# Will this change to a Trainium2 kernel pass its check?

The kernel runs 3 model parts in a row (nomic, lumina, bloom560) on the 8 cores of one Trainium2 chip. It is written with Tile and Bass and kept as a source tree under src/, which a build step joins into one file. The check builds it, runs it in the instruction-level simulator with the race detector on, and compares the outputs with a reference. The source before the change passes.

## The change

~~~diff
--- a/src/common/attention.py
+++ b/src/common/attention.py
@@ -1,6 +1,5 @@
 from typing import Any, Callable, NamedTuple
 from src.common.kinds import ACT, ALU, AX, BF, EXP_SET, F32, P
-LEAD = 1
 WARM = 4
 class Block(NamedTuple):
     q: Any
@@ -62,84 +61,88 @@
         slot, ps = self.next_st()
         for t in range(n):
             last = nc.tensor.matmul(ps[64:65, t * P : (t + 1) * P], low[:, t : t + 1], self.consts.ident, start=True, stop=True)
-        turned = self.free["low", i % 2] = pipe.mark("tensor", last)
+        self.turned = self.free["low", i % 2] = pipe.mark("tensor", last)
+        self.turned_at = slot
+    def copy_rows(self, b):
+        nc, pipe, slot = self.nc, self.pipe, self.turned_at
         engine = "vector" if self.single else "scalar"
         copy = nc.vector.tensor_copy if self.single else nc.scalar.copy
-        pipe.wait(engine, turned)
-        self.ready = self.free["st", slot] = pipe.mark(engine, copy(b.q[64:65, b.q0 : b.q0 + b.w], ps[64:65, : b.w]))
+        pipe.wait(engine, self.turned)
+        self.ready = self.free["st", slot] = pipe.mark(engine, copy(b.q[64:65, b.q0 : b.q0 + b.w], self.st[slot][64:65, : b.w]))
     def next_st(self):
         slot = self.n_st % 2
         self.n_st += 1
         self.pipe.wait("tensor", self.free.get(("st", slot)))
         return slot, self.st[slot]
-    def block(self, i, blocks, units):
-        nc, pipe, tiles, b = self.nc, self.pipe, self.nk // P, blocks[i]
-        mix, prob, slots = self.mix[i % 2], self.prob[i % 2], []
-        mine, later = units.get(i + 1, []), units.get(i + 2, [])
-        def scores(t):
-            slot, ps = self.next_st()
-            pipe.wait("tensor", self.ready)
-            one = nc.tensor.matmul(ps[:, : b.w], b.k[:, t * P : (t + 1) * P], b.q[:, b.q0 : b.q0 + b.w], start=True, stop=True)
-            slots.append((slot, pipe.mark("tensor", one)))
-        def take(these, n):
-            for _ in range(min(n, len(these))):
-                these.pop(0)()
-        def due(t):
-            n, steps = len(mine) + sum(taken), tiles - 2
-            return min(n, -(-(t + 1) * n // steps)) - sum(taken)
-        taken = []
-        scores(0)
-        scores(1)
-        for t in range(tiles):
-            slot, done = slots[t]
-            pipe.wait("scalar", done, self.free.get(("prob", i % 2)) if t == 0 else None)
-            made = pipe.mark("scalar", nc.scalar.activation(prob[:, t, : b.w], self.st[slot][:, : b.w], ACT.Exp, scale=self.scale))
-            self.free["st", slot] = made
-            if t == 1 and i:
-                self.inverse(i - 1, blocks[i - 1])
-            if t == 3 and i:
-                self.store(i - 1, blocks[i - 1])
-            if t == tiles - 1 and i + 1 < len(blocks):
-                self.rows(i + 1, blocks[i + 1])
-            if t + 2 < tiles:
-                scores(t + 2)
+    def scores_t(self, b, t):
+        slot, ps = self.next_st()
+        self.pipe.wait("tensor", self.ready)
+        one = self.nc.tensor.matmul(ps[:, : b.w], b.k[:, t * P : (t + 1) * P], b.q[:, b.q0 : b.q0 + b.w], start=True, stop=True)
+        self.waiting.append((slot, self.pipe.mark("tensor", one)))
+    def step(self, i, b, t, tiles):
+        nc, pipe, (slot, done) = self.nc, self.pipe, self.waiting.pop(0)
+        mix, prob = self.mix[i % 2], self.prob[i % 2]
+        pipe.wait("scalar", done, self.free.get(("prob", i % 2)) if t == 0 else None)
+        made = pipe.mark("scalar", nc.scalar.activation(prob[:, t, : b.w], self.st[slot][:, : b.w], ACT.Exp, scale=self.scale))
+        self.free["st", slot] = made
+        def add():
             pipe.wait("tensor", made, self.free.get(("mix", i % 2)) if t == 0 else None)
             last = nc.tensor.matmul(mix[:, : b.w], b.v(t), prob[:, t, : b.w], start=t == 0, stop=t == tiles - 1)
-            n = due(t)
-            take(mine, n)
-            taken.append(n)
-        self.free["prob", i % 2] = pipe.mark("tensor", last)
-        take(later, LEAD)
-    def inverse(self, i, b):
-        nc, pipe = self.nc, self.pipe
-        good, sums = halves(b.top)
+            if t == tiles - 1:
+                self.free["prob", i % 2] = pipe.mark("tensor", last)
+        return add
+    def end(self, i, b, part):
+        nc, pipe, (good, sums) = self.nc, self.pipe, halves(b.top)
         mix, inv = self.mix[i % 2], self.inv[i % 2]
-        pipe.wait("scalar", self.free["prob", i % 2], self.free.get(("inv", i % 2)))
-        pipe.wait("scalar", pipe.mark("scalar", nc.scalar.activation(inv[good, : b.w], mix[sums, : b.w], ACT.Ln)))
-        self.inverted = pipe.mark("scalar", nc.scalar.activation(inv[good, : b.w], inv[good, : b.w], ACT.Exp, scale=-1.0))
-    def store(self, i, b):
-        good, _ = halves(b.top)
-        self.pipe.wait("vector", self.inverted)
-        last = self.pipe.mark("vector", b.store(self.nc.vector, self.mix[i % 2][good, : b.w], self.inv[i % 2][good, : b.w]))
-        self.free["mix", i % 2] = self.free["inv", i % 2] = last
-        self.stored[id(b.home)] = (b.home, last)
+        if part == 0:
+            pipe.wait("scalar", self.free["prob", i % 2], self.free.get(("inv", i % 2)))
+            self.inverted = pipe.mark("scalar", nc.scalar.activation(inv[good, : b.w], mix[sums, : b.w], ACT.Ln))
+        elif part == 1:
+            pipe.wait("scalar", self.inverted)
+            self.inverted = pipe.mark("scalar", nc.scalar.activation(inv[good, : b.w], inv[good, : b.w], ACT.Exp, scale=-1.0))
+        else:
+            pipe.wait("vector", self.inverted)
+            last = pipe.mark("vector", b.store(nc.vector, mix[good, : b.w], inv[good, : b.w]))
+            self.free["mix", i % 2] = self.free["inv", i % 2] = last
+            self.stored[id(b.home)] = (b.home, last)
     def run(self, blocks, beside=()):
         self.nc.scalar.preload_act_table_set(EXP_SET)
         for _ in range(WARM):
             self.nc.tensor.matmul(self.mix[1][:], self.consts.ident, self.consts.low[:].rearrange("p m n -> p (m n)"), start=True, stop=True)
-        units = {i: self.score_units(i, b) for i, b in enumerate(blocks)}
-        first, beside = units.pop(0), list(beside)
+        tiles, turn_at, self.waiting = self.nk // P, self.nk // P // 2, []
+        first, beside = self.score_units(0, blocks[0]), list(beside)
         for n, unit in enumerate(first):
             unit()
             while len(beside) > (len(first) - 1 - n) // 2:
                 beside.pop(0)()
+        plan = []
+        for i in range(1, len(blocks)):
+            units = self.score_units(i, blocks[i])
+            last = tiles * (i - 1) + turn_at - 2
+            plan += [(last - (len(units) - 1 - n) * tiles // len(units), unit) for n, unit in enumerate(units)]
+        def take(g):
+            while plan and plan[0][0] <= g:
+                plan.pop(0)[1]()
         self.rows(0, blocks[0])
-        for _ in range(min(LEAD, len(units[1]))):
-            units[1].pop(0)()
-        for i in range(len(blocks)):
-            self.block(i, blocks, units)
-        self.inverse(i, blocks[i])
-        self.store(i, blocks[i])
+        self.copy_rows(blocks[0])
+        take(-1)
+        steps = [(i, b, t) for i, b in enumerate(blocks) for t in range(tiles)]
+        for _, b, t in steps[:2]:
+            self.scores_t(b, t)
+        for g, (i, b, t) in enumerate(steps):
+            add = self.step(i, b, t, tiles)
+            if i and t in (0, 2, 3):
+                self.end(i - 1, blocks[i - 1], (0, 2, 3).index(t))
+            if t == turn_at + 1 and i + 1 < len(blocks):
+                self.copy_rows(blocks[i + 1])
+            if g + 2 < len(steps):
+                self.scores_t(*steps[g + 2][1:])
+            add()
+            take(g)
+            if t == turn_at and i + 1 < len(blocks):
+                self.rows(i + 1, blocks[i + 1])
+        for part in range(3):
+            self.end(i, b, part)
 def bufs(make, tag, nk, chunk, first, last):
     out = [make(f"{tag}_prob{i}", nk // P * 1024, first, last) for i in range(2)]
     out += [make(f"{tag}_inv{i}", 2048, first, last) for i in range(2)]
--- a/src/common/rope.py
+++ b/src/common/rope.py
@@ -29,12 +29,13 @@
                 self.nc.tensor.transpose(ps[:, r, :], self.wide[i][:, r0 + r, :], self.consts.ident)
             (copy or self.nc.vector.tensor_copy)(home[:, :, r0 : r0 + step], ps[:].rearrange("q r p -> q p r"))
         return self.tables[i]
-def turn(nc, arena, consts_turn, tag, raw, cos, sin, n):
+def turn(nc, arena, consts, tag, raw, cos, sin, n):
     ps = arena.bank("turn", [P, n])
-    nc.tensor.matmul(ps[:], consts_turn, raw, start=True, stop=True)
     a = arena.tile(tag + "_ta", [P, 512], BF, bufs=2)
     b = arena.tile(tag + "_tb", [P, 512], BF, bufs=2)
     nc.vector.tensor_tensor(a[:, :n], raw, cos, ALU.mult)
-    nc.vector.tensor_tensor(b[:, :n], ps[:], sin, ALU.mult)
-    return a[:, :n], b[:, :n]
+    nc.vector.tensor_tensor(b[:, :n], raw, sin, ALU.mult)
+    nc.tensor.matmul(ps[:], consts.ident, a[:, :n], start=True, stop=False)
+    nc.tensor.matmul(ps[:], consts.turn_half, b[:, :n], start=False, stop=True)
+    return ps
 
--- a/src/nomic/inputs.py
+++ b/src/nomic/inputs.py
@@ -7,12 +7,12 @@
     tiles = []
     for t in range(0, TILES, 2):
         pair = arena.tile(f"n_x{t}", [P, 2, DIM], BF)
-        stream.load(pair, [(pair[:], src[:, t : t + 2, :])], "scalar" if t % 4 else "sync")
+        stream.load(pair, [(pair[:], src[:, t : t + 2, :])])
         tiles += [pair[:, 0, :], pair[:, 1, :]]
     return tiles
 def load_heads(arena, stream, ins, keys):
     tiles = [arena.tile(f"n_w{k}", [P, CHUNKS, 192], BF) for k in keys]
-    return [stream.load(w, [(w[:], ins[f"nomic_w_{k}"].rearrange("(p c) n -> p c n", p=P))], "scalar") for k, w in zip(keys, tiles)]
+    return [stream.load(w, [(w[:], ins[f"nomic_w_{k}"].rearrange("(p c) n -> p c n", p=P))]) for k, w in zip(keys, tiles)]
 def turn_x(nc, arena, consts, tiles, xt, t):
     ps = arena.bank("xt", [P, CHUNKS, P], BF)
     for c in range(CHUNKS):
@@ -30,7 +30,7 @@
     nc.gpsimd.dma_start(out=rest[:], in_=x[bass.ds(pid * REST, REST), :])
     return main, rest
 def load_tables(arena, stream, ins):
-    return rope.load_tables(arena, stream, "n", ins["nomic_cos"], ins["nomic_sin"], TOKENS, "scalar")
+    return rope.load_tables(arena, stream, "n", ins["nomic_cos"], ins["nomic_sin"], TOKENS)
 def load_columns(nc, arena, ins):
     return vectors.Columns(nc, arena, "n_vec", [(k, ins["nomic_" + k]) for k in ("g_a", "b_a")])
 def load_rows(nc, arena, ins):
--- a/src/nomic/qkv.py
+++ b/src/nomic/qkv.py
@@ -30,11 +30,10 @@
         nc, (n0, w) = self.nc, SPANS[n]
         span = slice(n0, n0 + w)
         raw = self.raw[which, n][:, :w]
-        a, b = rope.turn(nc, self.arena, self.consts.turn_half, "n", raw, self.cos[:, span], self.sin[:, span], w)
+        ps = rope.turn(nc, self.arena, self.consts, "n", raw, self.cos[:, span], self.sin[:, span], w)
         homes = [x[0:64, span] for x in self.k] if which else [self.q[0][0:64, span], self.both[64:128, span]]
         for h, home in enumerate(homes):
-            rows = slice(64 * h, 64 * h + 64)
-            nc.vector.tensor_tensor(home, a[rows], b[rows], ALU.add)
+            nc.scalar.copy(home, ps[64 * h : 64 * h + 64])
     def shared_half(self):
         nc, high = self.nc, slice(64, 128)
         for at, lo, hi, n in ((128, 256, 768, 512), (0, 0, 128, 128)):
@@ -61,20 +60,18 @@
         def pick():
             for i in range(2):
                 nc.vector.tensor_scalar(self.pick[:, i, :], self.consts.ident, self.consts.mask[:, i : i + 1], None, ALU.mult)
-        side = {0: (lambda: select(0),), 3: (lambda: select(1),), 4: (pick,), 5: (lambda: select(2),)}
+        side = {0: (lambda: select(0),), 1: (lambda: select(1), lambda: base.widen(0)), 2: (lambda: base.widen(1), lambda: select(2)), 5: (pick,)}
         units = [(which, n) for which in (0, 1) for n in range(len(SPANS))]
         for u in range(len(units) + 2):
             for step in side.get(u, ()):
                 step()
             if u < len(units):
                 self.project(*units[u])
-            if u == 0:
-                base.widen(0)
+            if u == 1:
                 self.cos = base.turn(0, "tab")
-            if u == 1:
-                base.widen(1)
+                self.consts.finish()
+            if u == 2:
                 self.sin = base.turn(1, "tab")
-                self.consts.finish()
             if u == len(units):
                 self.shared_half()
             if u >= 2:
~~~

## Review

The diff rewrites the loop of src/common/attention.py: scores, exponentials, row turns and stores now run in one global sequence. This look starts at that file, named in the first hunk, and asks which tiles, PSUM banks and free marks the class holds, and what score_units and rows write.

~~~text
$ cat -n src/common/attention.py | sed -n '1,80p'
1	from typing import Any, Callable, NamedTuple
2	from src.common.kinds import ACT, ALU, AX, BF, EXP_SET, F32, P
3	LEAD = 1
4	WARM = 4
5	class Block(NamedTuple):
6	    q: Any
7	    k: Any
8	    v: Callable
9	    q0: int
10	    w: int
11	    top: bool
12	    store: Callable
13	    home: Any = None
14	def halves(top):
15	    low, high = slice(0, 64), slice(64, 128)
16	    return (low, high) if top else (high, low)
17	class Attention:
18	    def __init__(self, arena, pipe, consts, tag, nk, chunk, scale):
19	        self.nc, self.pipe, self.consts, self.nk, self.chunk, self.scale = arena.nc, pipe, consts, nk, chunk, scale
20	        self.score = [arena.bank(f"score{i}", [P, 1024]) for i in range(2)]
21	        self.st = [arena.bank(f"st{i}", [P, 512]) for i in range(2)]
22	        self.mix = [arena.bank(f"mix{i}", [P, 512]) for i in range(2)]
23	        self.prob = [arena.tile(f"{tag}_prob{i}", [P, nk // P, 512], BF) for i in range(2)]
24	        self.inv = [arena.tile(f"{tag}_inv{i}", [P, 512], F32) for i in range(2)]
25	        self.single = nk == chunk
26	        self.neg = None if self.single else arena.tile(tag + "_neg", [P, 2, nk // chunk, 4], F32)
27	        self.low = arena.tile(tag + "_low", [P, 2, 4], BF)
28	        self.free = {}
29	        self.n_score = self.n_st = 0
30	        self.stored = {}
31	    def tiles(self):
32	        all3 = ("tensor", "vector", "scalar")
33	        out = [(t, ("tensor", "vector")) for t in self.score] + [(t, ("tensor", "scalar")) for t in self.prob]
34	        out += [(t, all3) for t in self.st]
35	        out += [(t, all3) for t in self.mix] + [(t, ("vector", "scalar")) for t in self.inv]
36	        out += [] if self.single else [(self.neg, ("vector",))]
37	        return out + [(self.low, ("tensor", "vector")), (self.consts.low, ("tensor",))]
38	    def score_units(self, i, b):
39	        def unit(t, c):
40	            slot = self.n_score % 2
41	            self.n_score += 1
42	            ps = self.score[slot]
43	            self.pipe.wait("tensor", self.free.get(("score", slot)))
44	            for j in range(0, self.chunk, 512):
45	                n, k0 = min(512, self.chunk - j), c * self.chunk + j
46	                last = self.nc.tensor.matmul(
47	                    ps[:, j : j + n], b.q[:, b.q0 + t * P : b.q0 + (t + 1) * P], b.k[:, k0 : k0 + n], start=True, stop=True
48	                )
49	            self.pipe.wait("vector", self.pipe.mark("tensor", last), self.free.get(("low", i % 2)) if self.single else None)
50	            out = self.low[:, i % 2, t : t + 1] if self.single else self.neg[:, i % 2, c, t : t + 1]
51	            best = self.nc.vector.reduce_max(out, ps[:, : self.chunk], AX.X, negate=True)
52	            self.free["score", slot] = self.maxima = self.pipe.mark("vector", best)
53	        return [lambda t=t, c=c: unit(t, c) for c in range(self.nk // self.chunk) for t in range(b.w // P)]
54	    def rows(self, i, b):
55	        nc, pipe, n = self.nc, self.pipe, b.w // P
56	        low, made = self.low[:, i % 2, :n], self.maxima
57	        if not self.single:
58	            neg = self.neg[:, i % 2]
59	            pipe.wait("vector", made, self.free.get(("low", i % 2)))
60	            made = pipe.mark("vector", nc.vector.tensor_tensor(low, neg[:, 0, :n], neg[:, 1, :n], ALU.min))
61	        pipe.wait("tensor", made)
62	        slot, ps = self.next_st()
63	        for t in range(n):
64	            last = nc.tensor.matmul(ps[64:65, t * P : (t + 1) * P], low[:, t : t + 1], self.consts.ident, start=True, stop=True)
65	        turned = self.free["low", i % 2] = pipe.mark("tensor", last)
66	        engine = "vector" if self.single else "scalar"
67	        copy = nc.vector.tensor_copy if self.single else nc.scalar.copy
68	        pipe.wait(engine, turned)
69	        self.ready = self.free["st", slot] = pipe.mark(engine, copy(b.q[64:65, b.q0 : b.q0 + b.w], ps[64:65, : b.w]))
70	    def next_st(self):
71	        slot = self.n_st % 2
72	        self.n_st += 1
73	        self.pipe.wait("tensor", self.free.get(("st", slot)))
74	        return slot, self.st[slot]
75	    def block(self, i, blocks, units):
76	        nc, pipe, tiles, b = self.nc, self.pipe, self.nk // P, blocks[i]
77	        mix, prob, slots = self.mix[i % 2], self.prob[i % 2], []
78	        mine, later = units.get(i + 1, []), units.get(i + 2, [])
79	        def scores(t):
80	            slot, ps = self.next_st()
~~~

Lines 54-74 show rows drawing its bank from next_st, which alternates two slots and waits on the last recorded free mark. Hazards from the diff: rows(i+1) now runs mid-block with two score tiles pending; copy_rows is later; the turn bank accumulates. Where are banks placed and the names st and turn declared?

~~~text
$ grep -rnE 'def bank|def mark|def wait|\.bank\(|BANK|n_st|\.rows\(|Attention\(' src
src/bloom560/inputs.py:56:        ps = arena.bank("b_vec", [P, 1])
src/bloom560/mlp.py:7:    ps = arena.bank("bq", [P, CHUNKS, TOKENS])
src/bloom560/mlp.py:20:    ps = arena.bank("bs", [P, HID_TILES, TOKENS])
src/bloom560/mlp.py:28:    ps = arena.bank("bq", [P, CHUNKS, TOKENS])
src/bloom560/mlp.py:40:    nat = arena.bank("bt", [TOKENS, CHUNKS, P], BF)
src/bloom560/cache.py:19:            ps = self.arena.bank(bank, [P, PARTS, P], BF)
src/bloom560/attend.py:11:    ps = arena.bank("bq", [P, 2, TOKENS])
src/bloom560/attend.py:14:    pv = arena.bank("bv", [TOKENS, P])
src/bloom560/attend.py:34:    past, new = arena.bank("bs", [P, PAST]), arena.bank("bn", [P, 1])
src/bloom560/attend.py:46:    pt = arena.bank("bt", [P, PARTS, P], BF)
src/bloom560/attend.py:56:    pnt = arena.bank("bn", [TOKENS, P], BF)
src/bloom560/attend.py:59:    mix = arena.bank("bm", [P, HEADS, 64])
src/bloom560/attend.py:68:    turned = arena.bank("bv", [P, TOKENS])
src/schedule.py:2:from src.banks import BANKS, STAGES
src/schedule.py:45:        arena = Arena(tc, sbuf, psum, BUFS, BANKS, STAGES)
src/schedule.py:76:        ps, ps_rest = arena.bank("acc6", [P, 1024]), arena.bank("r_acc", [n_config.REST, 1024])
src/schedule.py:93:        acc = arena.bank("acc6", [P, 1024])
src/banks.py:4:BANKS = {
src/common/transpose.py:6:        ps = arena.bank(bank, [P, 6, n], BF)
src/common/norm.py:14:            self.nc.vector.bn_stats(self.parts[:, self.at, :], x[:, n0 : n0 + self.group])
src/common/norm.py:33:    total = arena.bank("stat", [P, n])
src/common/norm.py:42:    var = arena.bank("stat", [P, n])
src/common/arena.py:3:from src.common.kinds import BANK, F32
src/common/arena.py:43:    def bank(self, name, shape, dtype=F32):
src/common/arena.py:45:        return self._psum.tile(list(shape), dtype, name=name, tag=f"{name}_{size}", bufs=slots, offset=first * BANK)
src/common/pipe.py:11:    def mark(self, engine, inst):
src/common/pipe.py:15:    def wait(self, engine, *marks):
src/common/kinds.py:9:BANK = 2048
src/common/project.py:12:    ps = arena.bank(bank, [128, 512])
src/common/rope.py:27:            ps = self.arena.bank(bank, [P, step, P], BF)
src/common/rope.py:33:    ps = arena.bank("turn", [P, n])
src/common/vectors.py:20:        ps = self.arena.bank(bank, [P, total], BF)
src/common/attention.py:20:        self.score = [arena.bank(f"score{i}", [P, 1024]) for i in range(2)]
src/common/attention.py:21:        self.st = [arena.bank(f"st{i}", [P, 512]) for i in range(2)]
src/common/attention.py:22:        self.mix = [arena.bank(f"mix{i}", [P, 512]) for i in range(2)]
src/common/attention.py:29:        self.n_score = self.n_st = 0
src/common/attention.py:71:        slot = self.n_st % 2
src/common/attention.py:72:        self.n_st += 1
src/common/attention.py:103:                self.rows(i + 1, blocks[i + 1])
src/common/attention.py:136:        self.rows(0, blocks[0])
(63 lines in all)
~~~

Banks come from src/banks.py through src/common/arena.py line 45, and marks from src/common/pipe.py. next_st, at lines 71 and 72, is the counter that both scores and rows advance. This look asks where st0, st1, turn and tab lie and how many slots each has.

~~~text
$ cat -n src/banks.py | sed -n '1,60p'
1	from src.common.arena import Banks
2	STAGES = ["n.in", "n.qkv", "n.att", "n.mix", "n.ffn", "n.ffn2", "n.ln2", "l.in", "n.rest", "l.qkv", "l.att", "l.mix", "l.ffn",
3	          "l.out", "b.in", "b.att", "b.mix", "b.ffn"]
4	BANKS = {
5	    "xt": Banks(0, 1, 4), "tab": Banks(6, 1, 2), "qk": Banks(2, 1, 2), "turn": Banks(4, 1, 2), "vec": Banks(6, 1, 1), "mod": Banks(7, 1, 1),
6	    **{f"{key}{i}": Banks(at, 1, 1) for key, places in (("ms", (0, 1)), ("qk", (2, 3, 6, 7)), ("turn", (4, 5)))
7	       for i, at in enumerate(places)},
8	    "score0": Banks(0, 2, 1), "score1": Banks(2, 2, 1), "st0": Banks(4, 1, 1), "st1": Banks(5, 1, 1),
9	    "mix0": Banks(6, 1, 1), "mix1": Banks(7, 1, 1),
10	    "acc6": Banks(0, 2, 1), "r_acc": Banks(2, 2, 1), "turned": Banks(6, 1, 1), "l_turned": Banks(6, 1, 2), "n_glu": Banks(4, 1, 2),
11	    "r_glu0": Banks(2, 1, 1), "r_glu1": Banks(3, 1, 1), "r_glu2": Banks(4, 1, 1),
12	    "mix_out0": Banks(0, 1, 1), "mix_out1": Banks(1, 1, 1), "mix_out2": Banks(2, 1, 1),
13	    "acc": Banks(0, 3, 1), "acc_other": Banks(3, 3, 1), "glu": Banks(6, 1, 2), "glu2": Banks(3, 1, 1), "glu3": Banks(4, 1, 1),
14	    "kt": Banks(3, 1, 2), "kt2": Banks(0, 1, 2), "b_vec": Banks(0, 1, 1), "bq": Banks(0, 1, 1), "bv": Banks(1, 1, 1), "bs": Banks(2, 1, 1), "bn": Banks(3, 1, 1),
15	    "bt": Banks(4, 1, 1), "bm": Banks(5, 1, 1), "stat": Banks(6, 1, 2),
16	}
~~~

The counter found at src/common/attention.py lines 70-74 advances for scores and rows alike, so the marks decide the order. This look at src/common/pipe.py, which the grep pointed to, asks what a mark is and whether a wait on a stale mark orders anything newer.

~~~text
$ cat -n src/common/pipe.py | sed -n '1,60p'
1	ENGINES = ("tensor", "vector", "scalar")
2	class Pipe:
3	    def __init__(self, tc, name):
4	        self.nc = tc.nc
5	        self.sems = {e: tc.alloc_semaphore(f"{name}_{e}") for e in ENGINES}
6	        self.begin()
7	    def begin(self):
8	        self.count = dict.fromkeys(ENGINES, 0)
9	        self.seen = {e: dict.fromkeys(ENGINES, 0) for e in ENGINES}
10	        self.done = {}
11	    def mark(self, engine, inst):
12	        inst.then_inc(self.sems[engine], 1)
13	        self.count[engine] += 1
14	        return engine, self.count[engine]
15	    def wait(self, engine, *marks):
16	        for mark in marks:
17	            if mark is not None and self.seen[engine][mark[0]] < mark[1]:
18	                getattr(self.nc, engine).wait_ge(self.sems[mark[0]], mark[1])
19	                self.seen[engine][mark[0]] = mark[1]
20	    def close(self, tiles, early=()):
21	        for engine in ENGINES:
22	            mine = [tile[:] for tile, engines in tiles if engine in engines]
23	            if self.count[engine]:
24	                self.done[(self.sems[engine], self.count[engine])] = mine
25	        for tile, (engine, count) in early:
26	            self.done.setdefault((self.sems[engine], count), []).append(tile[:])
~~~

src/banks.py lines 8-9 put st0 in bank 4 and st1 in bank 5, score0 and score1 in 0-3, mix in 6-7. A mark is a count, and Pipe.wait skips counts already seen, so a stale mark orders nothing newer. Which order did the old block keep in src/common/attention.py between rows, scores and the exponentials?

~~~text
$ cat -n src/common/attention.py | sed -n '75,154p'
75	    def block(self, i, blocks, units):
76	        nc, pipe, tiles, b = self.nc, self.pipe, self.nk // P, blocks[i]
77	        mix, prob, slots = self.mix[i % 2], self.prob[i % 2], []
78	        mine, later = units.get(i + 1, []), units.get(i + 2, [])
79	        def scores(t):
80	            slot, ps = self.next_st()
81	            pipe.wait("tensor", self.ready)
82	            one = nc.tensor.matmul(ps[:, : b.w], b.k[:, t * P : (t + 1) * P], b.q[:, b.q0 : b.q0 + b.w], start=True, stop=True)
83	            slots.append((slot, pipe.mark("tensor", one)))
84	        def take(these, n):
85	            for _ in range(min(n, len(these))):
86	                these.pop(0)()
87	        def due(t):
88	            n, steps = len(mine) + sum(taken), tiles - 2
89	            return min(n, -(-(t + 1) * n // steps)) - sum(taken)
90	        taken = []
91	        scores(0)
92	        scores(1)
93	        for t in range(tiles):
94	            slot, done = slots[t]
95	            pipe.wait("scalar", done, self.free.get(("prob", i % 2)) if t == 0 else None)
96	            made = pipe.mark("scalar", nc.scalar.activation(prob[:, t, : b.w], self.st[slot][:, : b.w], ACT.Exp, scale=self.scale))
97	            self.free["st", slot] = made
98	            if t == 1 and i:
99	                self.inverse(i - 1, blocks[i - 1])
100	            if t == 3 and i:
101	                self.store(i - 1, blocks[i - 1])
102	            if t == tiles - 1 and i + 1 < len(blocks):
103	                self.rows(i + 1, blocks[i + 1])
104	            if t + 2 < tiles:
105	                scores(t + 2)
106	            pipe.wait("tensor", made, self.free.get(("mix", i % 2)) if t == 0 else None)
107	            last = nc.tensor.matmul(mix[:, : b.w], b.v(t), prob[:, t, : b.w], start=t == 0, stop=t == tiles - 1)
108	            n = due(t)
109	            take(mine, n)
110	            taken.append(n)
111	        self.free["prob", i % 2] = pipe.mark("tensor", last)
112	        take(later, LEAD)
113	    def inverse(self, i, b):
114	        nc, pipe = self.nc, self.pipe
115	        good, sums = halves(b.top)
116	        mix, inv = self.mix[i % 2], self.inv[i % 2]
117	        pipe.wait("scalar", self.free["prob", i % 2], self.free.get(("inv", i % 2)))
118	        pipe.wait("scalar", pipe.mark("scalar", nc.scalar.activation(inv[good, : b.w], mix[sums, : b.w], ACT.Ln)))
119	        self.inverted = pipe.mark("scalar", nc.scalar.activation(inv[good, : b.w], inv[good, : b.w], ACT.Exp, scale=-1.0))
120	    def store(self, i, b):
121	        good, _ = halves(b.top)
122	        self.pipe.wait("vector", self.inverted)
123	        last = self.pipe.mark("vector", b.store(self.nc.vector, self.mix[i % 2][good, : b.w], self.inv[i % 2][good, : b.w]))
124	        self.free["mix", i % 2] = self.free["inv", i % 2] = last
125	        self.stored[id(b.home)] = (b.home, last)
126	    def run(self, blocks, beside=()):
127	        self.nc.scalar.preload_act_table_set(EXP_SET)
128	        for _ in range(WARM):
129	            self.nc.tensor.matmul(self.mix[1][:], self.consts.ident, self.consts.low[:].rearrange("p m n -> p (m n)"), start=True, stop=True)
130	        units = {i: self.score_units(i, b) for i, b in enumerate(blocks)}
131	        first, beside = units.pop(0), list(beside)
132	        for n, unit in enumerate(first):
133	            unit()
134	            while len(beside) > (len(first) - 1 - n) // 2:
135	                beside.pop(0)()
136	        self.rows(0, blocks[0])
137	        for _ in range(min(LEAD, len(units[1]))):
138	            units[1].pop(0)()
139	        for i in range(len(blocks)):
140	            self.block(i, blocks, units)
141	        self.inverse(i, blocks[i])
142	        self.store(i, blocks[i])
143	def bufs(make, tag, nk, chunk, first, last):
144	    out = [make(f"{tag}_prob{i}", nk // P * 1024, first, last) for i in range(2)]
145	    out += [make(f"{tag}_inv{i}", 2048, first, last) for i in range(2)]
146	    out += [] if nk == chunk else [make(tag + "_neg", 8 * (nk // chunk) * 4, first, last)]
147	    return out + [make(tag + "_low", 16, first, last)]
~~~

Line 102 placed rows at the last tile, when lines 96-97 had exponentiated both slots; the diff places it at turn_at with tiles g+1 and g+2 unread. The other hunks remain open: who calls rope.turn and consts.finish, and where is attention run?

~~~text
$ grep -rnE 'rope\.turn|turn_half|def finish|finish\(\)|def load\(|LEAD|inverse\(|\.run\(|\.block\(|Attention\(|attention\.|consts\.mask|widen\(|SPANS|\bCHUNK\b' src
src/bloom560/inputs.py:38:    def load(self, stream, ins):
src/schedule.py:65:        heads.run(tiles, raw, tables)
src/schedule.py:94:        glu.run(nc, arena, "n", "n_glu", x1t[:].unsqueeze(1), blocks, len(blocks), [(acc, slice(0, n_config.MAIN), 1)], n_config.DIM, hooks=hooks)
src/schedule.py:116:            q, k, v = heads.run(tc)
src/schedule.py:128:        x2, both = l_mix.run(nc, arena, consts, total, gate_a, y, ahead.scale_m, ahead.mod)
src/schedule.py:136:        def finish_rest():
src/common/stream.py:10:    def load(self, tile, parts, queue="sync"):
src/common/stream.py:35:    def load(self, n=None):
src/common/consts.py:33:        self.ident, self.turn_half, self.turn_pair, self.head_mean = (low[:, i, :] for i in range(4))
src/common/consts.py:42:    def finish(self):
src/common/rope.py:14:    def widen(self, i, h=None):
src/common/attention.py:3:LEAD = 1
src/common/attention.py:99:                self.inverse(i - 1, blocks[i - 1])
src/common/attention.py:112:        take(later, LEAD)
src/common/attention.py:113:    def inverse(self, i, b):
src/common/attention.py:137:        for _ in range(min(LEAD, len(units[1]))):
src/common/attention.py:140:            self.block(i, blocks, units)
src/common/attention.py:141:        self.inverse(i, blocks[i])
src/nomic/inputs.py:23:    nc.vector.tensor_scalar(own, raw[:, :, 0:64], consts.mask[:, 0:1], None, ALU.mult)
src/nomic/inputs.py:24:    nc.vector.scalar_tensor_tensor(own, raw[:, :, 64:128], consts.mask[:, 1:2], own, ALU.mult, ALU.add)
src/nomic/plan.py:27:    *attention.bufs(Buf, "n", TOKENS, KEY_CHUNK, "n.att", "n.att"),
src/nomic/rest.py:41:    def finish(self, rows):
src/nomic/attend.py:26:    att = Attention(arena, pipe, consts, "n", TOKENS, KEY_CHUNK, SCALE)
src/nomic/attend.py:28:    both = [Block(q[1], k[1], lambda t: v[:, t, 1, :], q0, w, False, _shared_store(send[1], q0, consts.mask), send[1]) for q0, w in SHARED_BLOCKS]
src/nomic/attend.py:31:        att.run(own + both, [lambda g=g: heads.values(att, g) for g in range(-(-TILES // 4))])
src/nomic/attend.py:32:        pipe.close(att.tiles() + [(v, ("tensor", "scalar")), (consts.mask, ("vector",)), *[(x, ("tensor", "scalar")) for x in q],
src/nomic/qkv.py:5:SPANS = ((0, 512), (512, 512), (1024, 256))
src/nomic/qkv.py:24:        nc, (n0, w) = self.nc, SPANS[n]
src/nomic/qkv.py:30:        nc, (n0, w) = self.nc, SPANS[n]
src/nomic/qkv.py:33:        a, b = rope.turn(nc, self.arena, self.consts.turn_half, "n", raw, self.cos[:, span], self.sin[:, span], w)
src/nomic/qkv.py:63:                nc.vector.tensor_scalar(self.pick[:, i, :], self.consts.ident, self.consts.mask[:, i : i + 1], None, ALU.mult)
src/nomic/qkv.py:65:        units = [(which, n) for which in (0, 1) for n in range(len(SPANS))]
src/nomic/qkv.py:72:                base.widen(0)
src/nomic/qkv.py:75:                base.widen(1)
src/nomic/qkv.py:77:                self.consts.finish()
src/build.py:158:def load(name):
src/lumina/tables.py:5:def load(arena, stream, ins):
src/lumina/tables.py:29:        steps = [lambda i=i, h=h: self.base.widen(i, h) for i in range(2) for h in range(2)]
src/lumina/mlp.py:9:    glu.run(nc, arena, "l", "glu", both[:], blocks, HID_CORE // glu.WIDE, [(other, OTHER, 1), (own, OWN, LAG)], DIM,
src/lumina/plan.py:38:    *attention.bufs(Buf, "l", TOKENS, TOKENS, "l.att", "l.att"),
(43 lines in all)
~~~

The grep listed 40 of 43 lines; in them rope.turn is called at src/nomic/qkv.py line 33, and src/nomic/attend.py lines 26-32 run the attention. Lumina callers were not shown. This look asks how many blocks nomic runs, which q and k tiles they use, and how the pipe section closes.

~~~text
$ cat -n src/nomic/attend.py | sed -n '1,50p'
1	from src.common import exchange
2	from src.common.attention import Attention, Block, halves
3	from src.common.kinds import ALU, BF, P
4	from src.nomic.config import BLOCK, KEY_CHUNK, MAIN, QUERY_BLOCKS, REST, SCALE, SHARED_BLOCKS, TILES, TOKENS
5	def _own_store(send, q0, w):
6	    n = REST if q0 < 256 else MAIN
7	    if q0 < 256:
8	        out = send[:, q0 // REST : (q0 + w) // REST, MAIN:BLOCK]
9	    else:
10	        out = send[:, (q0 - 256) // MAIN : (q0 - 256 + w) // MAIN, 0:MAIN]
11	    cut = lambda x: x.rearrange("p (s n) -> p s n", n=n)
12	    return lambda vector, mix, inv: vector.tensor_tensor(out, cut(mix), cut(inv), ALU.mult)
13	def _shared_store(send, q0, mask):
14	    n, cols = (REST, slice(MAIN, BLOCK)) if q0 == 0 else (MAIN, slice(0, MAIN))
15	    good, _ = halves(False)
16	    cut = lambda x: x.rearrange("p (s n) -> p s n", n=n)
17	    def store(vector, mix, inv):
18	        for half in range(2):
19	            out, keep = send[good, 4 * half : 4 * half + 4, cols], mask[good, half : half + 1]
20	            last = vector.scalar_tensor_tensor(out, cut(mix), keep, cut(inv), ALU.mult, ALU.mult)
21	        return last
22	    return store
23	def attend(nc, tc, arena, pipe, consts, heads):
24	    q, k, v = heads.q, heads.k, heads.v
25	    send = [arena.tile("n_send0", [64, 8, BLOCK], BF), arena.tile("n_send1", [P, 8, BLOCK], BF)]
26	    att = Attention(arena, pipe, consts, "n", TOKENS, KEY_CHUNK, SCALE)
27	    own = [Block(q[0], k[0], lambda t: v[:, t, 0, :], q0, w, True, _own_store(send[0], q0, w), send[0]) for q0, w in QUERY_BLOCKS]
28	    both = [Block(q[1], k[1], lambda t: v[:, t, 1, :], q0, w, False, _shared_store(send[1], q0, consts.mask), send[1]) for q0, w in SHARED_BLOCKS]
29	    pipe.begin()
30	    with tc.tile_critical(name="n_att", done=pipe.done):
31	        att.run(own + both, [lambda g=g: heads.values(att, g) for g in range(-(-TILES // 4))])
32	        pipe.close(att.tiles() + [(v, ("tensor", "scalar")), (consts.mask, ("vector",)), *[(x, ("tensor", "scalar")) for x in q],
33	                                  *[(x, ("tensor",)) for x in [*k, heads.xt, heads.sel]]], att.stored.values())
34	    recv = arena.tile("n_recv", [P, 8, BLOCK], BF)
35	    exchange.all_to_all(tc, [[(recv[0:64], send[0][:]), (recv[64:128], send[1][64:128])]], "R p S n -> S p R n")
36	    return recv
~~~

The block list and tile count matter to the slot order at turn_at. The qkv hunks, shown in the diff, change the turn and its readers; this look asks what raw, cos, sin, pick and the q and k homes are, and whether any read now precedes its write.

~~~text
$ cat -n src/nomic/qkv.py | sed -n '1,80p'
1	from src.common import project, rope
2	from src.common.kinds import ALU, BF, P
3	from src.nomic import inputs
4	from src.nomic.config import CHUNKS, HALF, TILES, TOKENS
5	SPANS = ((0, 512), (512, 512), (1024, 256))
6	class Heads:
7	    def __init__(self, nc, arena, consts):
8	        self.nc, self.arena, self.consts = nc, arena, consts
9	        self.xt = arena.tile("n_xt", [P, CHUNKS, TOKENS], BF)
10	        self.sel = arena.tile("n_wsel", [P, 3, CHUNKS, 128], BF)
11	        self.k = [arena.tile(f"n_k{i}", [P, TOKENS], BF) for i in range(2)]
12	        self.q = [arena.tile("n_q0", [P, TOKENS], BF), arena.tile("n_q1", [P, HALF], BF)]
13	        self.both = arena.tile("n_qall", [P, TOKENS], BF)
14	        for tile in self.q + self.k:
15	            nc.gpsimd.memset(tile[64:128, :], 0.0)
16	        for tile in self.k:
17	            nc.gpsimd.memset(tile[64:65, :], 1.0)
18	        self.v = arena.tile("n_v", [P, TILES, 2, 128], BF)
19	        nc.gpsimd.memset(self.v[:, :, 0, 64:128], 1.0)
20	        nc.gpsimd.memset(self.v[:, :, 1, 0:64], 1.0)
21	        self.pick = arena.tile("n_pick", [P, 2, P], BF)
22	        self.raw = {}
23	    def project(self, which, n):
24	        nc, (n0, w) = self.nc, SPANS[n]
25	        ps = self.arena.bank("qk", [P, w])
26	        project.accumulate(nc, ps[:], ((self.sel[:, which, c, :], self.xt[:, c, n0 : n0 + w]) for c in range(CHUNKS)))
27	        self.raw[which, n] = self.arena.tile("n_raw", [P, 512], BF, bufs=4)
28	        nc.scalar.copy(self.raw[which, n][:, :w], ps[:])
29	    def rotate(self, which, n):
30	        nc, (n0, w) = self.nc, SPANS[n]
31	        span = slice(n0, n0 + w)
32	        raw = self.raw[which, n][:, :w]
33	        a, b = rope.turn(nc, self.arena, self.consts.turn_half, "n", raw, self.cos[:, span], self.sin[:, span], w)
34	        homes = [x[0:64, span] for x in self.k] if which else [self.q[0][0:64, span], self.both[64:128, span]]
35	        for h, home in enumerate(homes):
36	            rows = slice(64 * h, 64 * h + 64)
37	            nc.vector.tensor_tensor(home, a[rows], b[rows], ALU.add)
38	    def shared_half(self):
39	        nc, high = self.nc, slice(64, 128)
40	        for at, lo, hi, n in ((128, 256, 768, 512), (0, 0, 128, 128)):
41	            ps = self.arena.bank("qk", [64, n])
42	            for i, first in enumerate((lo, hi)):
43	                nc.tensor.matmul(ps[:], self.pick[high, i, high], self.both[high, first : first + n], start=i == 0, stop=i == 1)
44	            nc.scalar.copy(self.q[1][0:64, at : at + n], ps[:])
45	    def values(self, att, g):
46	        nc, pipe, t0, slot = self.nc, att.pipe, 4 * g, g % 2
47	        n, ps = min(4, TILES - t0), att.mix[slot][:].rearrange("p (t n) -> p t n", n=P)
48	        pipe.wait("tensor", att.free.get(("mix", slot)))
49	        for t in range(n):
50	            tok = slice((t0 + t) * P, (t0 + t + 1) * P)
51	            last = project.accumulate(nc, ps[:, t, :], ((self.xt[:, c, tok], self.sel[:, 2, c, :]) for c in range(CHUNKS)))
52	        pipe.wait("scalar", pipe.mark("tensor", last))
53	        nc.scalar.copy(self.v[:, t0 : t0 + n, 0, 0:64], ps[:, :n, 0:64])
54	        att.free["mix", slot] = pipe.mark("scalar", nc.scalar.copy(self.v[:, t0 : t0 + n, 1, 64:128], ps[:, :n, 64:128]))
55	    def run(self, tiles, raw, tables):
56	        nc = self.nc
57	        for t in range(TILES):
58	            inputs.turn_x(nc, self.arena, self.consts, tiles, self.xt, t)
59	        select = lambda i: inputs.select_heads(nc, self.consts, raw, self.sel, i)
60	        base = rope.Tables(nc, self.arena, self.consts, "n", tables)
61	        def pick():
62	            for i in range(2):
63	                nc.vector.tensor_scalar(self.pick[:, i, :], self.consts.ident, self.consts.mask[:, i : i + 1], None, ALU.mult)
64	        side = {0: (lambda: select(0),), 3: (lambda: select(1),), 4: (pick,), 5: (lambda: select(2),)}
65	        units = [(which, n) for which in (0, 1) for n in range(len(SPANS))]
66	        for u in range(len(units) + 2):
67	            for step in side.get(u, ()):
68	                step()
69	            if u < len(units):
70	                self.project(*units[u])
71	            if u == 0:
72	                base.widen(0)
73	                self.cos = base.turn(0, "tab")
74	            if u == 1:
75	                base.widen(1)
76	                self.sin = base.turn(1, "tab")
77	                self.consts.finish()
78	            if u == len(units):
79	                self.shared_half()
80	            if u >= 2:
~~~

The earlier list of 43 lines was cut before the Lumina callers of the attention, and its pattern did not ask for the sizes. This look asks what TOKENS, KEY_CHUNK and the block lists are in both models, and who else calls turn, since its signature and return value change in the diff.

~~~text
$ grep -rnE '^(TOKENS|TILES|KEY_CHUNK|.*_BLOCKS|BLOCKS)\b.*=|import .*(turn|rope)|rope\.|Attention\(|att\.run|[^_a-z]turn\(|Block\(' src
src/bloom560/config.py:1:TOKENS, DIM, CHUNKS = 16, 1024, 8
src/bloom560/inputs.py:52:        self.vecs = self.columns.turn(consts, "b_vec")
src/bloom560/cache.py:16:    def turn(self, nc, consts, half, bank):
src/schedule.py:73:        n_cols, l_vecs = n_cols.turn(consts), l_vecs.turn(consts)
src/schedule.py:126:        cache.turn(nc, consts, 0, "kt")
src/schedule.py:146:        turn_keys = lambda: cache.turn(nc, consts, 1, "kt2")
src/common/rope.py:23:    def turn(self, i, bank="vec", copy=None):
src/common/rope.py:32:def turn(nc, arena, consts_turn, tag, raw, cos, sin, n):
src/common/vectors.py:18:    def turn(self, consts, bank="vec"):
src/common/attention.py:5:class Block(NamedTuple):
src/common/glu.py:3:TILES = WIDE // P
src/nomic/config.py:1:TOKENS, DIM, HIDDEN = 1280, 768, 3072
src/nomic/config.py:7:QUERY_BLOCKS = ((256, 512), (768, 512), (0, 256))
src/nomic/config.py:9:SHARED_BLOCKS = ((128, 512), (0, 128))
src/nomic/config.py:10:KEY_CHUNK = 640
src/nomic/inputs.py:2:from src.common import project, rope, vectors
src/nomic/inputs.py:33:    return rope.load_tables(arena, stream, "n", ins["nomic_cos"], ins["nomic_sin"], TOKENS, "scalar")
src/nomic/attend.py:26:    att = Attention(arena, pipe, consts, "n", TOKENS, KEY_CHUNK, SCALE)
src/nomic/attend.py:27:    own = [Block(q[0], k[0], lambda t: v[:, t, 0, :], q0, w, True, _own_store(send[0], q0, w), send[0]) for q0, w in QUERY_BLOCKS]
src/nomic/attend.py:28:    both = [Block(q[1], k[1], lambda t: v[:, t, 1, :], q0, w, False, _shared_store(send[1], q0, consts.mask), send[1]) for q0, w in SHARED_BLOCKS]
src/nomic/attend.py:31:        att.run(own + both, [lambda g=g: heads.values(att, g) for g in range(-(-TILES // 4))])
src/nomic/qkv.py:1:from src.common import project, rope
src/nomic/qkv.py:33:        a, b = rope.turn(nc, self.arena, self.consts.turn_half, "n", raw, self.cos[:, span], self.sin[:, span], w)
src/nomic/qkv.py:60:        base = rope.Tables(nc, self.arena, self.consts, "n", tables)
src/nomic/qkv.py:73:                self.cos = base.turn(0, "tab")
src/nomic/qkv.py:76:                self.sin = base.turn(1, "tab")
src/lumina/config.py:1:TOKENS, HALF_DIM, DIM, HIDDEN = 1024, 768, 1536, 4096
src/lumina/config.py:6:QUERY_BLOCKS = (((0, 512), (512, 512)), ((0, 512), (512, 256), (768, 256)), ((0, 512), (512, 512)))
src/lumina/tables.py:1:from src.common import rope
src/lumina/tables.py:6:    return rope.load_tables(arena, stream, "l", ins["lumina_cos"], ins["lumina_sin"], TOKENS)
src/lumina/tables.py:10:        self.base, self.out = rope.Tables(nc, arena, consts, "l", nat, pairs=True), {}
src/lumina/tables.py:30:        steps += [self.swapped] + [lambda i=i: self.base.turn(i) for i in range(2)] + [lambda i=i: self.scale(i) for i in range(3)]
src/lumina/attend.py:12:    att = Attention(arena, pipe, consts, "l", TOKENS, TOKENS, SCALE)
src/lumina/attend.py:14:        Block(q[h], k[h], lambda t, h=h: v[:, t, h, :], q0, w, h != 1, _store(send[h], h != 1, q0, w), send[h])
src/lumina/attend.py:19:        att.run(blocks)
src/lumina/qkv.py:5:TILES = ((1, "k"), (0, "q"), (2, "qk"))
~~~

Nomic has 1280 keys, so 10 tiles and turn_at 5, and five blocks; Lumina has 1024, so 8 tiles and turn_at 4. Values keep their marks. The rope hunk multiplies by sin before the turn: do rows i and i+32 of the table hold the same sine?

~~~text
$ cat -n src/common/rope.py | sed -n '1,42p'
1	from src.common.kinds import ALU, BF, P
2	def load_tables(arena, stream, tag, cos, sin, tokens, queue="sync"):
3	    out = []
4	    for key, src in (("cos", cos), ("sin", sin)):
5	        nat = arena.tile(f"{tag}_{key}_nat", [P, tokens // P, 32], BF)
6	        out.append(stream.load(nat, [(nat[:], src.rearrange("(p r) e -> p r e", p=P))], queue))
7	    return out
8	class Tables:
9	    def __init__(self, nc, arena, consts, tag, nat, pairs=False):
10	        self.nc, self.arena, self.consts, self.tag, self.nat, self.pairs = nc, arena, consts, tag, nat, pairs
11	        self.near = nat[0].shape[1]
12	        self.wide = [arena.tile(f"{tag}_{key}_wide", [P, self.near, P], BF) for key in ("cos", "sin")]
13	        self.tables = [arena.tile(f"{tag}_{key}", [P, self.near * P], BF) for key in ("cos", "sin")]
14	    def widen(self, i, h=None):
15	        nc, nat, near = self.nc, self.nat[i], self.near
16	        cut = self.wide[i][:] if h is None else self.wide[i][:, :, 64 * h : 64 * h + 64]
17	        if self.pairs:
18	            dst = cut.rearrange("p t (e r) -> p t e r", r=2)
19	            nc.scalar.copy(dst, nat[:].unsqueeze(3).to_broadcast([P, near, 32, 2]))
20	        else:
21	            dst = cut.rearrange("p t (r e) -> p t r e", e=32)
22	            nc.scalar.copy(dst, nat[:].unsqueeze(2).to_broadcast([P, near, dst.shape[2], 32]))
23	    def turn(self, i, bank="vec", copy=None):
24	        home = self.tables[i][:].rearrange("q (p r) -> q p r", r=self.near)
25	        step = self.near if self.near <= 8 else self.near // 2
26	        for r0 in range(0, self.near, step):
27	            ps = self.arena.bank(bank, [P, step, P], BF)
28	            for r in range(step):
29	                self.nc.tensor.transpose(ps[:, r, :], self.wide[i][:, r0 + r, :], self.consts.ident)
30	            (copy or self.nc.vector.tensor_copy)(home[:, :, r0 : r0 + step], ps[:].rearrange("q r p -> q p r"))
31	        return self.tables[i]
32	def turn(nc, arena, consts_turn, tag, raw, cos, sin, n):
33	    ps = arena.bank("turn", [P, n])
34	    nc.tensor.matmul(ps[:], consts_turn, raw, start=True, stop=True)
35	    a = arena.tile(tag + "_ta", [P, 512], BF, bufs=2)
36	    b = arena.tile(tag + "_tb", [P, 512], BF, bufs=2)
37	    nc.vector.tensor_tensor(a[:, :n], raw, cos, ALU.mult)
38	    nc.vector.tensor_tensor(b[:, :n], ps[:], sin, ALU.mult)
39	    return a[:, :n], b[:, :n]
~~~

The diff passes consts.turn_half into a second accumulating matmul and moves consts.finish next to the cosine turn. src/common/consts.py, found by the grep at lines 33 and 42, should show when ident and turn_half are written and what finish makes. Is either read before it is written?

~~~text
$ cat -n src/common/consts.py | sed -n '1,60p'
1	import numpy as np
2	import concourse.bass as bass
3	from src.common.arena import Buf
4	from src.common.kinds import BF, F32, P
5	def _tables():
6	    eye = np.eye(P, dtype=np.float32)
7	    half = np.zeros((P, P), np.float32)
8	    pair = np.zeros((P, P), np.float32)
9	    heads = np.zeros((P, P), np.float32)
10	    for h in (0, 64):
11	        for i in range(32):
12	            half[h + 32 + i, h + i], half[h + i, h + 32 + i] = -1, 1
13	            pair[h + 2 * i + 1, h + 2 * i], pair[h + 2 * i, h + 2 * i + 1] = -1, 1
14	        heads[h : h + 64, h : h + 64] = 1 / 64
15	    return np.stack([eye, half, pair, heads], axis=1)
16	BUFS = [
17	    Buf("c_f32", 4 * P * 4, "n.in", "b.ffn"),
18	    Buf("c_bf", 4 * P * 2, "n.in", "b.ffn"),
19	    Buf("c_mask", 8, "n.in", "b.ffn"),
20	    Buf("c_ones_f", P * 4, "n.in", "b.ffn"),
21	    Buf("c_ones_b", P * 2, "n.in", "b.ffn"),
22	]
23	class Consts:
24	    def __init__(self, nc, arena):
25	        table = nc.inline_tensor(_tables(), name="const_mats")
26	        self.nc = nc
27	        mats = self.mats = arena.tile("c_f32", [P, 4, P], F32)
28	        low = self.low = arena.tile("c_bf", [P, 4, P], BF)
29	        nc.scalar.dma_start(out=mats[:, 0, :], in_=table[:, 0, :])
30	        nc.gpsimd.dma_start(out=mats[:, 1:, :], in_=table[:, 1:, :])
31	        nc.vector.tensor_copy(low[:, 0, :], mats[:, 0, :])
32	        self.ident_f = mats[:, 0, :]
33	        self.ident, self.turn_half, self.turn_pair, self.head_mean = (low[:, i, :] for i in range(4))
34	        masks = nc.inline_tensor(np.array([[1 - r % 2, r % 2] for r in range(8)], np.float32), name="const_mask")
35	        self.mask = arena.tile("c_mask", [P, 2], F32)
36	        self.pid = nc.gpsimd.partition_id()
37	        nc.gpsimd.dma_start(out=self.mask[:], in_=masks[bass.ds(self.pid, 1), :].squeeze(0).partition_broadcast(P))
38	        self.ones_f = arena.tile("c_ones_f", [P, P], F32)
39	        self.ones_b = arena.tile("c_ones_b", [P, P], BF)
40	        nc.vector.memset(self.ones_f[:], 1.0)
41	        nc.vector.memset(self.ones_b[:], 1.0)
42	    def finish(self):
43	        self.nc.vector.tensor_copy(self.low[:, 1:, :], self.mats[:, 1:, :])
~~~

The input hunks drop the scalar queue, so the nomic loads fall back to the default queue, sync. This look asks how a load orders its queue against others, and whether putting every load on sync can block or reuse a semaphore.

~~~text
$ cat -n src/common/stream.py | sed -n '1,60p'
1	from src.common.kinds import BF, P
2	PAGE = 12288
3	PAGES = 9
4	DEPTH = 12
5	class Stream:
6	    def __init__(self, tc, arena):
7	        self.tc, self.nc, self.arena = tc, tc.nc, arena
8	        self.sems = [tc.alloc_semaphore(f"load{i}") for i in range(DEPTH)]
9	        self.turn, self.behind = 0, []
10	    def load(self, tile, parts, queue="sync"):
11	        engine = getattr(self.nc, queue)
12	        sem = self.sems[self.turn % DEPTH]
13	        self.turn += 1
14	        with self.tc.tile_critical(done={(sem, 16 * len(parts)): [tile[:], *(ap.tensor.ap() for ap in self.behind)]}):
15	            if self.behind:
16	                engine.keepalive_nop([engine.lower_ap(ap) for ap in self.behind])
17	                self.behind = []
18	            for to, src in parts:
19	                engine.dma_start(out=to, in_=src).then_inc(sem, 16)
20	        return tile
21	    def hold(self, *aps):
22	        self.behind = list(aps)
23	    def blank(self):
24	        return self.arena.tile("page", [P, PAGE // 2], BF, bufs=PAGES)
25	    def page(self, *views):
26	        page, at, out = self.blank(), 0, []
27	        for (c, n), _ in views:
28	            out.append(page[:, at : at + c * n].rearrange("p (c n) -> p c n", c=c))
29	            at += c * n
30	        self.load(page, [(ap, src) for ap, (_, src) in zip(out, views)])
31	        return out
32	class Pages:
33	    def __init__(self, loads):
34	        self.loads, self.blocks, self.result = loads, [], None
35	    def load(self, n=None):
36	        while n is None or n > 0:
37	            try:
38	                got = next(self.loads)
39	            except StopIteration as end:
40	                self.result = end.value
41	                break
42	            if got is not None:
43	                self.blocks.append(got)
44	            n = None if n is None else n - 1
45	        return self.result
46	    def __getitem__(self, i):
47	        self.load(max(0, i + 1 - len(self.blocks)))
48	        return self.blocks[i]
~~~

The rope tables repeat their 32 values per group, by rope.py lines 21-22, so sine and turn commute in value; ident and turn_half are filled by consts.py lines 31 and 43 before their first use; loads share one rotation of semaphores, by stream.py line 12, on either queue, though what stands ahead on sync was not read. The open slot reuse in attention.py weighs most. Does the check report it?

## Verdict

1. The change moves rows(i+1) from the last tile of a block to t == turn_at, behind scores(g+2), and copies the row one step later.
2. Before: attention.py lines 96-104 issued the last Exp, freeing both st slots, before rows took a slot; the next block's scores followed it.
3. Now: after step(g), tiles g+1 and g+2 fill both slots, st0 and st1 (banks.py line 8, banks 4 and 5). next_st (lines 70-74) is modulo 2, so rows gets the slot of g+1.
4. The guard is free["st", slot], a mark of the Exp of g-1. Pipe.wait (pipe.py lines 15-19) therefore orders nothing against the Exp of g+1, which waits just for its own scores. In nomic, turn_at is 5 of 10 tiles: g = 5, scores(6) is in st1, scores(7) in st0, and rows writes row 64 of st1. Nothing orders the tensor write with the scalar read. Next, scores(8) overwrites st0 after copy_rows, before the Exp of tile 7.
5. These waits form no cycle on the lines read: copy_rows waits for rows, rows for earlier maxima.
6. Rope: the tables repeat (rope.py lines 21-22), so the product commutes with turn_half; finish precedes rotate. A bf16 rounding difference is likely small.
7. Loads on sync: semaphore rotation is unchanged (stream.py lines 12-14); the queue's other traffic was not read and stays open, weighed low.
8. Outcome: a race on st1 between the tensor engine and the scalar engine.

Forecast: data race.

## The check

~~~text
tile_stack_nomic_lumina_bloom560.py: 45 modules, 1879 lines
E   concourse.bass_interp.WorkerRaceCondition: Worker process crashed during simulation: 1 (exit code 1), 2 (exit code 1), 3 (exit code 1), 4 (exit code 1), 5 (exit code 1), 6 (exit code 1), 7 (exit code 1), 8 (exit code 1)
E   Worker 1 raised bass_rust.PsumBankConflict: PSUM bank conflict (core 0): PE WRITE(st1_522) and the earlier Activation READ(st1_522) both use PSUM bank 5, partitions 64-95, and nothing orders them: the earlier instruction is Activation instruction #45 and engine PE is only synchronized with Activation instructions through #44. Two engines may not access one 2048-byte PSUM bank within the same 32-partition quadrant at the same time, reads included and whether or not their bytes overlap (here partitions 0-127 on Activation and 64-64 on PE): the bank is one single-ported RAM per partition and the hardware does not arbitrate. On trn2 the NEFF runs to completion and NRT reports TRAINIUM_NC_ERROR_TYPE_PSUM_COLLISION (NRT_EXEC_COMPLETED_WITH_ERR, code 1004), a colliding read can return corrupted data and a colliding Activation or DVE write is mostly dropped; measured for every pairing of a PE write, an Activation read or write and a DVE read or write in one block, clean across quadrants and across banks. Order the two with a semaphore wait, or put them on different banks. (neuron-cc's sc
E   Prior Instruction I-734 : ACT Activation wait:S[att_tensor]>=27 out=[dt.bfloat16@n_prob0_525_set+3072:[[5120, 128], [1, 512]]] in=[dt.float32@st1_522_set:[[512, 128], [1, 512]], 0, 0.125, 0] func=ActivationFunctionType.Exp  update:S[att_scalar]++1 layer=timed_kernel/n_att
E   Current Instruction I-729 :  PE Matmult wait:S[att_vector]>=18 out=[dt.float32@st1_522_set+32768:[[512, 1], [1, 128]]] in=[dt.bfloat16@c_bf_103_set:[[512, 128], [1, 128]], dt.bfloat16@n_low_530_set+4:[[8, 128], [1, 1]]] start_tensor_calc=True stop_tensor_calc=True tile_size=(128, 32) tile_position=(0, 64)  layer=timed_kernel/n_att
E   Prior READ AP: PhysicalAccessPattern(ap=[[512, 128], [1, 512]], offset=0, dtype=dt.float32, dynamic_ap_info=None, memref='st1_522', memsetref='st1_522_set', shape_register=None, bass_ap=None)
E   Current WRITE AP: PhysicalAccessPattern(ap=[[512, 1], [1, 128]], offset=32768, dtype=dt.float32, dynamic_ap_info=None, memref='st1_522', memsetref='st1_522_set', shape_register=None, bass_ap=None)
E   Prior Instruction Traceback:
E     File "test_sim_stack_nomic_lumina_bloom560.py", line 1161, in test_tile_stack_nomic_lumina_bloom560
E       _rtest()
E     File "test_sim_stack_nomic_lumina_bloom560.py", line 867, in test_tile_stack_nomic_lumina_bloom560
E       _ret = tile_stack_nomic_lumina_bloom560_kernel(tc, ins, outs)
E     File "src/main.py:17, in tile_stack_nomic_lumina_bloom560_kernel
E       schedule__run(tc, ins, outs)
E     File "src/schedule.py:49, in schedule__run
E       schedule___layers(nc, tc, arena, stream, consts, common_pipe__Pipe(tc, "att"), ins, outs, tiles)
E     File "src/schedule.py:71, in schedule___layers
E       recv = nomic_attend__attend(nc, tc, arena, pipe, consts, heads)
E     File "src/nomic/attend.py:31, in nomic_attend__attend
E       att.run(own + both, [lambda g=g: heads.values(att, g) for g in range(-(-nomic_config__TILES // 4))])
E     File "src/common/attention.py:133, in run
E       add = self.step(i, b, t, tiles)
E     File "src/common/attention.py:86, in step
E       made = pipe.mark("scalar", nc.scalar.activation(prob[:, t, : b.w], self.st[slot][:, : b.w], common_kinds__ACT.Exp, scale=self.scale))
E   Current Instruction Traceback:
E     File "test_sim_stack_nomic_lumina_bloom560.py", line 1161, in test_tile_stack_nomic_lumina_bloom560
E       _rtest()
E     File "test_sim_stack_nomic_lumina_bloom560.py", line 867, in test_tile_stack_nomic_lumina_bloom560
E       _ret = tile_stack_nomic_lumina_bloom560_kernel(tc, ins, outs)
E     File "src/main.py:17, in tile_stack_nomic_lumina_bloom560_kernel
E       schedule__run(tc, ins, outs)
E     File "src/schedule.py:49, in schedule__run
E       schedule___layers(nc, tc, arena, stream, consts, common_pipe__Pipe(tc, "att"), ins, outs, tiles)
E     File "src/schedule.py:71, in schedule___layers
E       recv = nomic_attend__attend(nc, tc, arena, pipe, consts, heads)
E     File "src/nomic/attend.py:31, in nomic_attend__attend
E       att.run(own + both, [lambda g=g: heads.values(att, g) for g in range(-(-nomic_config__TILES // 4))])
E     File "src/common/attention.py:143, in run
E       self.rows(i + 1, blocks[i + 1])
E     File "src/common/attention.py:63, in rows
E       last = nc.tensor.matmul(ps[64:65, t * common_kinds__P : (t + 1) * common_kinds__P], low[:, t : t + 1], self.consts.ident, start=True, stop=True)
E   (The other workers' errors are in this exception's `raised`, and on stderr.)
1 failed
~~~

## Finding the cause

The check named the race on st1: rows writes it while Exp #45 may still read it, so the hazard fired at nomic's first t == turn_at. Score slots are free between a reduction and the next unit. Does taking a score slot for the row cure this race, and does the rest pass?

The message names PE writing st1, partition 64, in rows, while the Activation Exp #45 issued by step still reads st1 and PE is ordered through #44. At t == turn_at the change calls rows after scores(g+2), so tiles g+1 and g+2 fill both st slots. next_st gives rows the slot of tile g+1, and free["st", slot] still holds the mark of the Exp of g-1. The old block called rows at t == tiles - 1, when both slots had been read. The row does not belong in a rotation of two that runs two tiles ahead. The score slots have an order that fits: take(g) precedes rows, copy_rows precedes take(g+1), so the free mark of the score slot is current. The patch also lists the scalar engine for score in tiles().

~~~diff
--- a/src/common/attention.py
+++ b/src/common/attention.py
@@ -29,7 +29,7 @@
         self.stored = {}
     def tiles(self):
         all3 = ("tensor", "vector", "scalar")
-        out = [(t, ("tensor", "vector")) for t in self.score] + [(t, ("tensor", "scalar")) for t in self.prob]
+        out = [(t, all3) for t in self.score] + [(t, ("tensor", "scalar")) for t in self.prob]
         out += [(t, all3) for t in self.st]
         out += [(t, all3) for t in self.mix] + [(t, ("vector", "scalar")) for t in self.inv]
         out += [] if self.single else [(self.neg, ("vector",))]
@@ -58,7 +58,10 @@
             pipe.wait("vector", made, self.free.get(("low", i % 2)))
             made = pipe.mark("vector", nc.vector.tensor_tensor(low, neg[:, 0, :n], neg[:, 1, :n], ALU.min))
         pipe.wait("tensor", made)
-        slot, ps = self.next_st()
+        slot = self.n_score % 2
+        self.n_score += 1
+        ps = self.score[slot]
+        pipe.wait("tensor", self.free.get(("score", slot)))
         for t in range(n):
             last = nc.tensor.matmul(ps[64:65, t * P : (t + 1) * P], low[:, t : t + 1], self.consts.ident, start=True, stop=True)
         self.turned = self.free["low", i % 2] = pipe.mark("tensor", last)
@@ -68,7 +71,7 @@
         engine = "vector" if self.single else "scalar"
         copy = nc.vector.tensor_copy if self.single else nc.scalar.copy
         pipe.wait(engine, self.turned)
-        self.ready = self.free["st", slot] = pipe.mark(engine, copy(b.q[64:65, b.q0 : b.q0 + b.w], self.st[slot][64:65, : b.w]))
+        self.ready = self.free["score", slot] = pipe.mark(engine, copy(b.q[64:65, b.q0 : b.q0 + b.w], self.score[slot][64:65, : b.w]))
     def next_st(self):
         slot = self.n_st % 2
         self.n_st += 1
~~~

The race on st1 should be gone, since the row is written to a score slot after its last reader and copied before that slot's next unit. The rest of the kernel likely passes the race detector and the comparison; the order of the sync queue is the part least examined.

~~~text
tile_stack_nomic_lumina_bloom560.py: 45 modules, 1882 lines
Relative error of output 0 in the simulator: 3.917e-03
Relative error of output 1 in the simulator: 4.542e-03
Relative error of output 2 in the simulator: 5.939e-03
1 passed
~~~

The fix was run again with one part left out at a time (lines of the changed kernel):
- src/common/attention.py:32: not needed, the check passes without it.
- src/common/attention.py:61: needed; without it: E   concourse.bass_interp.WorkerRaceCondition: Worker process crashed during simulation: 1 (exit code 1), 2 (exit code 1), 3 (exit code 1), 4 (exit code 1), 5 (exit code 1), 6 (exit code 1), 7 (exit c
- src/common/attention.py:71: needed; without it: E   concourse.bass_interp.WorkerFailure: Worker process crashed during simulation: 1 (exit code 1), 2 (exit code 1), 3 (exit code 1), 4 (exit code 1), 5 (exit code 1), 6 (exit code 1), 7 (exit code 1)

What is left of the fix, which passes:

~~~diff
--- a/src/common/attention.py
+++ b/src/common/attention.py
@@ -58,7 +58,10 @@
             pipe.wait("vector", made, self.free.get(("low", i % 2)))
             made = pipe.mark("vector", nc.vector.tensor_tensor(low, neg[:, 0, :n], neg[:, 1, :n], ALU.min))
         pipe.wait("tensor", made)
-        slot, ps = self.next_st()
+        slot = self.n_score % 2
+        self.n_score += 1
+        ps = self.score[slot]
+        pipe.wait("tensor", self.free.get(("score", slot)))
         for t in range(n):
             last = nc.tensor.matmul(ps[64:65, t * P : (t + 1) * P], low[:, t : t + 1], self.consts.ident, start=True, stop=True)
         self.turned = self.free["low", i % 2] = pipe.mark("tensor", last)
@@ -68,7 +71,7 @@
         engine = "vector" if self.single else "scalar"
         copy = nc.vector.tensor_copy if self.single else nc.scalar.copy
         pipe.wait(engine, self.turned)
-        self.ready = self.free["st", slot] = pipe.mark(engine, copy(b.q[64:65, b.q0 : b.q0 + b.w], self.st[slot][64:65, : b.w]))
+        self.ready = self.free["score", slot] = pipe.mark(engine, copy(b.q[64:65, b.q0 : b.q0 + b.w], self.score[slot][64:65, : b.w]))
     def next_st(self):
         slot = self.n_st % 2
         self.n_st += 1
~~~

## Why

In src/common/attention.py the change calls rows(i + 1) at t == turn_at, after the scores of tiles g+1 and g+2 were issued into both st slots. next_st alternates two slots, so rows got the slot of tile g+1, while free["st", slot] still held the mark of the Exp of g-1. The check reported a PE write to st1, partition 64, unordered with Activation instruction #45, with PE synchronized through #44. Moving the row to a score slot, with its wait and its copy, passed; rows still runs at turn_at.

In these runs, reusing an st slot held where the free mark waited on came from the read of the slot's latest occupant, and failed where it came from an earlier occupant's.

Read before the verdict: src/common/attention.py:1-80, src/banks.py:1-60, src/common/pipe.py:1-60, src/common/attention.py:75-154, src/nomic/attend.py:1-50, src/nomic/qkv.py:1-80, src/common/rope.py:1-42, src/common/consts.py:1-60, src/common/stream.py:1-60.
